# Will this change to a Trainium2 kernel pass its check?

The kernel runs 3 model parts in a row (pe, gru, lumina) on the 8 cores of one Trainium2 chip. It is written with Tile and Bass and kept as a source tree under src/, which a build step joins into one file. The check builds it, runs it in the instruction-level simulator with the race detector on, and compares the outputs with a reference. The source before the change passes.

## The change

~~~diff
--- a/src/common/vectors.py
+++ b/src/common/vectors.py
@@ -33,7 +33,7 @@
     flat = ap[:, :].flatten() if len(ap.shape) == 2 else ap[:]
     return flat.rearrange("(r p) -> r p", p=P)
 def load_early(k, batch):
-    sb, ins, engine = k.sb, k.ins, k.nc.scalar
+    sb, ins, engine = k.sb, k.ins, k.nc.gpsimd
     batch.load(engine, sb.v_ga[:, :], ins["pe_g_a"][:].rearrange("(p c) -> p c", c=8))
     batch.load(engine, sb.v_ba[:, :], ins["pe_b_a"][:].rearrange("(p c) -> p c", c=8))
     for i, name in enumerate(("pe_b_q", "pe_b_k", "pe_b_v")):
--- a/src/pe/attention.py
+++ b/src/pe/attention.py
@@ -5,7 +5,7 @@
 BANKS_MAX, BANKS_SCORE, BANKS_OUT, BANKS_EARLY = banks.of("max")[::2], banks.of("score"), banks.of("out"), banks.of("tile")
 JOBS = [(j, h) for j in range(len(CHUNKS)) for h in range(2)]
 LEAD = 1
-EARLY = 2
+EARLY = 1
 LATER = (1, 3)
 class State:
     def __init__(self, k):
@@ -89,9 +89,9 @@
     maxes = s.maxes
     units = [unit for job in JOBS for unit in units_of(job)]
     later = {}
-    for _ in range(5):
+    for call in p.beside:
         maxes.pop(0)()
-    p.rest()
+        call()
     for _ in range(LEAD):
         maxes.pop(0)()
     for i in range(len(units) + 2 + LATER[-1]):
@@ -101,7 +101,7 @@
             maxes.pop(0)()
         if 2 <= i < len(units) + 2:
             job, t, tiles = units[i - 2]
-            k.pe.after(k.dve, p.values[2] if t + tiles > 8 else None)
+            k.pe.after(k.dve, p.values[min((t + tiles - 1) // 4, 2)])
             value(k, s, job, t, tiles)
             if t + tiles == TILES:
                 later[i + LATER[0]] = lambda job=job: invert(k, s, job)
--- a/src/pe/first.py
+++ b/src/pe/first.py
@@ -1,12 +1,13 @@
-from src.common import banks, rope, tables
+from src.common import banks, rope
+from src.common.warm import warm
 from src.pe import attention, norm, project
 from src.pe.config import CHUNKS, TILES, by_block
 IDLE = {0: 10, 1: 3, 2: 3, 3: 3}
-def blank(k):
-    nc, sb = k.nc, k.sb
-    k.pool.chain(nc.gpsimd.memset(sb.pe_va[:, :, 64:192], 1.0))
-    k.pool.chain(nc.gpsimd.memset(sb.pe_qa[64:128, :, :], 0.0))
-    return k.pool.chain(nc.gpsimd.memset(sb.pe_ka[64:128, :, :], 1.0))
+def blank(k, i):
+    sb, j, h = k.sb, i // 2 % 2, i % 2
+    cols = slice(640 * j, 640 * j + 640)
+    part, value = ((sb.pe_qa[64:128, h, cols], 0.0), (sb.pe_ka[64:128, h, cols], 1.0), (sb.pe_va[:, 5 * h : 5 * h + 5, 64:192], 1.0))[i // 4]
+    return k.pool.chain(k.nc.gpsimd.memset(part, value))
 class First:
     def __init__(self, k, loads):
         self.k, self.loads, self.n, self.p = k, loads, norm.Norm(), project.Chunks()
@@ -15,6 +16,7 @@
         for t in tiles:
             norm.stats(self.k, self.n, t, self.loads.x[t])
             norm.rows(self.k, self.n, t)
+            self.p.blank = blank(self.k, t)
     def scale(self, t):
         norm.scale(self.k, self.n, t)
     def turn(self, t):
@@ -27,8 +29,8 @@
         self.k.pe.after(self.k.dve, self.scaled)
     def product(self, i, which):
         project.product(self.k, self.p, i, CHUNKS[i], which)
-    def value_product(self, i):
-        self.marks[i] = project.value_product(self.k, self.p, i, CHUNKS[i])
+    def value_product(self, i, *tiles):
+        self.marks[i] = project.value_product(self.k, self.p, i, CHUNKS[i], tiles)
     def values(self, i):
         project.values(self.k, self.p, i, CHUNKS[i], self.marks[i], self.bias)
     def spread(self, i):
@@ -41,8 +43,6 @@
         project.turn(self.k, self.p, i, CHUNKS[i], self.tables[i], which, line or self.k.act, bank)
 def run(k, loads):
     f = First(k, loads)
-    f.p.blank = blank(k)
-    tables.use(k, tables.GATES)
     loads.consts.done(k.pe)
     f.stats(0, 1)
     for t in range(3):
@@ -56,6 +56,7 @@
     f.fold()
     f.spread(0)
     f.turn(4)
+    warm(k, project.BANK_SPARE, 5)
     f.scale(5)
     f.stats(6)
     f.ready(0)
@@ -70,41 +71,39 @@
     f.stats(8)
     f.scale(7)
     f.turn(7)
-    f.value_product(0)
+    f.value_product(0, 0, 1, 2, 3)
     f.table(1)
     f.stats(9)
     f.spread(2)
     f.scale(8)
     f.turn(8)
+    f.scale(9)
+    f.rotate(0, 1)
     f.ready(1)
     f.product(1, 1)
-    f.scale(9)
     f.turn(9)
-    f.rotate(0, 1)
     f.rotate(0, 0, line=k.dve)
+    f.product(1, 0)
     f.values(0)
-    f.product(1, 0)
     f.table(2)
     f.rotate(1, 1)
     s = attention.begin(k, f.p, f.n)
     s.early(k, 2)
     f.ready(2)
     f.product(2, 1)
-    s.early(k, 2)
+    f.rotate(1, 0)
+    s.early(k, 1)
+    f.product(2, 0)
     f.rotate(2, 1)
-    f.product(2, 0)
-    s.early(k, 2)
-    f.value_product(1)
-    s.early(k, 2)
-    f.rotate(1, 0)
-    f.values(1)
-    f.value_product(2)
+    s.early(k, 1)
     p = f.p
-    k.norms, p.last, p.angles = f.n, f.marks[2], f.tables[2]
-    def rest():
+    k.norms, p.tables = f.n, f.tables[2]
+    def last():
         k.pe.after(k.act, k.act.n)
         f.rotate(2, 0, project.BANK_SPARE)
+        f.values(1)
+        f.value_product(2, 0, 1)
         f.values(2)
-    p.rest = rest
+    p.beside = (lambda: None, lambda: f.value_product(1, 0, 1), lambda: f.value_product(1, 2, 3), lambda: None, last)
     return p, s
 
--- a/src/pe/layer.py
+++ b/src/pe/layer.py
@@ -17,7 +17,8 @@
     loads = Loads(k)
     load.x_tiles(k, loads.x)
     consts.load(k, loads.consts)
-    load.projection_weights(k, loads.qkv, loads.x[0])
+    tables.use(k, tables.GATES)
+    load.projection_weights(k, loads.qkv)
     vectors.load_early(k, loads.early)
     load.angles(k, loads.angles)
     vectors.load_late(k, loads.late)
@@ -29,7 +30,7 @@
     for key, out, in_ in (*load.output_weights(k), *load.up_weights(k), *load.down_weights(k)[:4]):
         k.stream.push(key, out, in_)
     projected, s = first.run(k, loads)
-    k.pe.after(k.act, projected.angles)
+    k.pe.after(k.act, projected.tables)
     k.cols = vectors.turn(k, loads.late, project.BANK_SPARE)
     silu = mod.condition(k, (k.pool, k.cols))
     attention.run(k, projected, s)
--- a/src/pe/load.py
+++ b/src/pe/load.py
@@ -13,8 +13,7 @@
     mine = x[bass.ds(k.pid, 1)]
     batch.load(nc.sync, sb.pe_xo[:, 0], mine[0:1, 0:8].squeeze(0))
     batch.load(nc.sync, sb.pe_xo[0:32, 1], mine[0:1, 8:10].squeeze(0))
-def projection_weights(k, batch, first):
-    first.done(k.act)
+def projection_weights(k, batch):
     for i, name in enumerate(("pe_w_q", "pe_w_k", "pe_w_v")):
         batch.load(k.nc.scalar, k.sb.w_qkv[:, i], k.ins[name][:, :].rearrange("(p k) n -> p k n", k=8))
 def output_weights(k):
--- a/src/pe/project.py
+++ b/src/pe/project.py
@@ -40,12 +40,12 @@
     before = s.turns.get((i - 2, which))
     k.act.after(k.dve, before.raw if before else None)
     s.raw[i, which] = k.act.mark(nc.scalar.activation(out=sb.pe_qb[:, i % 2, which, 0:n], in_=ps, func=ACT.Identity, bias=sb.v_cqk[:, which : which + 1], scale=1.0))
-def value_product(k, s, i, chunk):
+def value_product(k, s, i, chunk, tiles):
     nc, sb = k.nc, k.sb
     _, _, t0, n, _, _ = chunk
     ps = sb.bank(BANK_V)[:, 0:n]
     k.pe.after(k.dve, s.values.get(i - 1))
-    for t in range(n // P):
+    for t in tiles:
         for c in range(KC):
             at = t0 + t * P
             inst = nc.tensor.matmul(ps[:, t * P : (t + 1) * P], lhsT=sb.pe_hT[:, c, at : at + P], rhs=sb.w_qkv[:, 2, c], start=(c == 0), stop=(c == KC - 1))
~~~

## Review

The change moves loads to another queue, splits the blanking memsets and reorders attention work. What follows from line 80 to line 109 of src/pe/first.py before the change, and what did p.rest, p.last and p.angles carry?

~~~text
$ cat -n src/pe/first.py | sed -n '80,109p'
80	    f.product(1, 1)
81	    f.scale(9)
82	    f.turn(9)
83	    f.rotate(0, 1)
84	    f.rotate(0, 0, line=k.dve)
85	    f.values(0)
86	    f.product(1, 0)
87	    f.table(2)
88	    f.rotate(1, 1)
89	    s = attention.begin(k, f.p, f.n)
90	    s.early(k, 2)
91	    f.ready(2)
92	    f.product(2, 1)
93	    s.early(k, 2)
94	    f.rotate(2, 1)
95	    f.product(2, 0)
96	    s.early(k, 2)
97	    f.value_product(1)
98	    s.early(k, 2)
99	    f.rotate(1, 0)
100	    f.values(1)
101	    f.value_product(2)
102	    p = f.p
103	    k.norms, p.last, p.angles = f.n, f.marks[2], f.tables[2]
104	    def rest():
105	        k.pe.after(k.act, k.act.n)
106	        f.rotate(2, 0, project.BANK_SPARE)
107	        f.values(2)
108	    p.rest = rest
109	    return p, s
~~~

The change also edits src/pe/project.py, where value products and turns carry their waits. Which marks does each of product, value_product, values and turn wait for?

~~~text
$ cat -n src/pe/project.py | sed -n '1,74p'
1	from src.common import banks, rope
2	from src.common.names import ACT, ALU, P
3	from src.pe.config import KC
4	BANK_Q, BANK_K, BANKS_TURN, BANK_V, BANK_SPARE = (banks.of(n) for n in ("q", "k", "pair", "v", "spare"))
5	def fold(k, weights, early):
6	    nc, sb = k.nc, k.sb
7	    weights.done(k.pe)
8	    early.done(k.pe)
9	    ps, pv = sb.bank(BANK_Q), sb.bank(BANK_K)[:, 0:P]
10	    for i in range(2):
11	        for c in range(KC):
12	            nc.tensor.matmul(ps[:, i : i + 1], lhsT=sb.w_qkv[:, i, c], rhs=sb.v_ba[:, c : c + 1], start=(c == 0), stop=False)
13	        inst = nc.tensor.matmul(ps[:, i : i + 1], lhsT=sb.v_bqkv[:, i], rhs=sb.k_ones[0:1, 0:1], start=False, stop=True)
14	    qk = k.pe.mark(inst)
15	    for c in range(KC):
16	        nc.tensor.matmul(pv, lhsT=sb.v_ba[:, c : c + 1].broadcast_to([P, P]), rhs=sb.w_qkv[:, 2, c], start=(c == 0), stop=False)
17	    v = k.pe.mark(nc.tensor.matmul(pv, lhsT=sb.k_ones[0:1, :], rhs=sb.v_bqkv[:, 2], start=False, stop=True))
18	    early.done(k.dve)
19	    gains = k.dve.mark(nc.vector.tensor_copy(sb.v_gaf[:, :], sb.v_ga[:, :]))
20	    k.dve.after(k.pe, qk)
21	    nc.vector.tensor_copy(sb.v_cqk[:, :], ps[:, 0:2])
22	    k.act.after(k.pe, v)
23	    bias = k.act.mark(nc.scalar.copy(sb.pe_cvb[:, :], pv))
24	    k.dve.after(k.pe, v)
25	    k.dve.after(k.dve, gains)
26	    for c in range(KC):
27	        inst = nc.vector.tensor_scalar_mul(sb.w_qkv[:, :, c], sb.w_qkv[:, :, c], sb.v_gaf[:, c : c + 1])
28	    return k.dve.mark(inst), bias
29	class Chunks:
30	    def __init__(self):
31	        self.raw, self.turns, self.values = {}, {}, {}
32	def product(k, s, i, chunk, which):
33	    nc, sb = k.nc, k.sb
34	    _, _, t0, n, _, _ = chunk
35	    ps = sb.bank((BANK_Q, BANK_K)[which])[:, 0:n]
36	    k.pe.after(k.act, s.raw.get((i - 1, which)))
37	    for c in range(KC):
38	        inst = nc.tensor.matmul(ps, lhsT=sb.w_qkv[:, which, c], rhs=sb.pe_hT[:, c, t0 : t0 + n], start=(c == 0), stop=(c == KC - 1))
39	    k.act.after(k.pe, k.pe.mark(inst))
40	    before = s.turns.get((i - 2, which))
41	    k.act.after(k.dve, before.raw if before else None)
42	    s.raw[i, which] = k.act.mark(nc.scalar.activation(out=sb.pe_qb[:, i % 2, which, 0:n], in_=ps, func=ACT.Identity, bias=sb.v_cqk[:, which : which + 1], scale=1.0))
43	def value_product(k, s, i, chunk):
44	    nc, sb = k.nc, k.sb
45	    _, _, t0, n, _, _ = chunk
46	    ps = sb.bank(BANK_V)[:, 0:n]
47	    k.pe.after(k.dve, s.values.get(i - 1))
48	    for t in range(n // P):
49	        for c in range(KC):
50	            at = t0 + t * P
51	            inst = nc.tensor.matmul(ps[:, t * P : (t + 1) * P], lhsT=sb.pe_hT[:, c, at : at + P], rhs=sb.w_qkv[:, 2, c], start=(c == 0), stop=(c == KC - 1))
52	    return k.pe.mark(inst)
53	def turn(k, s, i, chunk, tables, which, line, bank=None):
54	    sb = k.sb
55	    _, _, t0, n, _, _ = chunk
56	    cols, dst = slice(t0, t0 + n), (sb.pe_qa, sb.pe_ka)[which]
57	    k.dve.after(k.act, tables)
58	    before, t1, t2 = s.turns.get((i - 1, which)), sb.pe_t1[:, which, 0:n], sb.pe_t2[:, which, 0:n]
59	    mark = rope.products(k, sb.pe_qb[:, i % 2, which, 0:n], (k.act, s.raw[i, which]), sb.pe_cosT[:, cols], sb.pe_sinT[:, cols], t1, t2, before.turned if before else None)
60	    if before:
61	        before.hold(k.pe)
62	    outs = [(slice(0, 64), dst[0:64, 0, cols], line), (slice(64, 128), dst[0:64, 1, cols], line)]
63	    s.turns[i, which] = rope.add(k, mark, BANKS_TURN[which] if bank is None else bank, n, t1, t2, outs)
64	def values(k, s, i, chunk, mark, bias):
65	    nc, sb = k.nc, k.sb
66	    _, _, t0, n, _, _ = chunk
67	    ps = sb.bank(BANK_V)[:, 0:n].rearrange("p (t f) -> p t f", f=P)
68	    a, tiles = t0 // P, n // P
69	    k.dve.after(k.pe, mark)
70	    k.dve.after(k.act, bias)
71	    for h, at in ((0, 0), (1, 192)):
72	        add = sb.pe_cvb[:, 64 * h : 64 * h + 64].unsqueeze(1).broadcast_to([P, tiles, 64])
73	        inst = nc.vector.tensor_tensor(out=sb.pe_va[:, a : a + tiles, at : at + 64], in0=ps[:, :, 64 * h : 64 * h + 64], in1=add, op=ALU.add)
74	    s.values[i] = k.dve.mark(inst)
~~~

src/pe/project.py showed value_product waiting only for the previous chunk's values mark, and turn waiting for the act table mark. Hazards now named: pe_va, pe_qa and pe_ka read before memset or rotation, lost queue waits. How does src/pe/attention.py order its maxes, scores and values?

~~~text
$ cat -n src/pe/attention.py | sed -n '1,60p'
1	from src.common import banks, softmax, tables
2	from src.common.names import AXIS, P
3	from src.pe.config import CHUNKS, SCALE, TILES
4	PIECES = ((0, 512), (512, 768))
5	BANKS_MAX, BANKS_SCORE, BANKS_OUT, BANKS_EARLY = banks.of("max")[::2], banks.of("score"), banks.of("out"), banks.of("tile")
6	JOBS = [(j, h) for j in range(len(CHUNKS)) for h in range(2)]
7	LEAD = 1
8	EARLY = 2
9	LATER = (1, 3)
10	class State:
11	    def __init__(self, k):
12	        self.max_ring, self.score_ring = softmax.Pass(BANKS_MAX), softmax.Pass(BANKS_SCORE)
13	        self.early_ring = softmax.Pass(BANKS_EARLY)
14	        self.rows, self.scored, self.weighed, self.inverse, self.divided = {}, {}, {}, {}, {}
15	        self.first, self.maxes = [], []
16	        for i, job in enumerate(JOBS):
17	            first, second, finish = max_units(k, self, job, self.early_ring if i < EARLY else self.max_ring)
18	            (self.first if i < EARLY else self.maxes).extend(first)
19	            self.maxes += [*second, finish]
20	    def early(self, k, count):
21	        for _ in range(count):
22	            self.first.pop(0)()
23	def max_units(k, s, job, ring):
24	    sb, nc = k.sb, k.nc
25	    j, h = job
26	    _, _, t0, n, _, _ = CHUNKS[j]
27	    tiles = n // P
28	    def unit(t, i):
29	        k0, width = PIECES[i]
30	        softmax.max_unit(k, (ring, s.max_ring)[i], sb.pe_qa[:, h, t0 + t * P : t0 + (t + 1) * P], sb.pe_ka[:, h], k0, width, sb.pe_m2[:, h, t, i : i + 1])
31	    def finish():
32	        m = sb.pe_m1[:, h, 0:tiles]
33	        k.dve.after(*s.max_ring.read[s.max_ring.count - 1])
34	        mark = k.dve.mark(nc.vector.reduce_max(out=m, in_=sb.pe_m2[:, h, 0:tiles], axis=AXIS.X))
35	        s.rows[job] = softmax.max_rows(k, m, mark, tiles, s.max_ring, sb.pe_qa[64:65, h, t0 : t0 + n], k.dve)
36	    return [lambda t=t: unit(t, 0) for t in range(tiles)], [lambda t=t: unit(t, 1) for t in range(tiles)], finish
37	def units_of(job):
38	    tiles = 512 // CHUNKS[job[0]][3]
39	    return [(job, t, tiles) for t in range(0, TILES, tiles)]
40	def score(k, s, job, t, tiles):
41	    sb, (j, h) = k.sb, job
42	    _, _, t0, n, _, _ = CHUNKS[j]
43	    probs = (sb.pe_PT0, sb.pe_PT1)[h]
44	    if t == 0:
45	        k.pe.after(k.dve, s.rows[job])
46	    free = (k.pe, s.weighed.get((j - 1, h, t + tiles - 1)))
47	    keys = [sb.pe_ka[:, h, u * P : (u + 1) * P] for u in range(t, t + tiles)]
48	    s.scored[job, t] = softmax.score_unit(k, s.score_ring, sb.pe_qa[:, h, t0 : t0 + n], keys, n, SCALE, probs[:, t : t + tiles, 0:n], free)
49	def value(k, s, job, t, tiles):
50	    sb, (j, h) = k.sb, job
51	    n = CHUNKS[j][3]
52	    probs = (sb.pe_PT0, sb.pe_PT1)[h]
53	    if t == 0:
54	        k.pe.after(k.dve, s.divided.get((j - 1, h)))
55	    for u in range(t, t + tiles):
56	        s.weighed[j, h, u] = softmax.value_unit(k, sb.bank(BANKS_OUT[h])[:, 0:n], sb.pe_va[:, u, h * P : h * P + P], probs[:, u, 0:n], s.scored[job, t], u == 0, u == TILES - 1)
57	def invert(k, s, job):
58	    sb, (j, h) = k.sb, job
59	    n = CHUNKS[j][3]
60	    mine, sums = softmax.halves(h == 1)
~~~

Lines 1 to 60 of src/pe/attention.py are printed. How do the remaining lines 60 to 111 run the maxes and the values, and which wait guards pe_va there?

~~~text
$ cat -n src/pe/attention.py | sed -n '60,111p'
60	    mine, sums = softmax.halves(h == 1)
61	    k.act.after(k.pe, s.weighed[j, h, TILES - 1])
62	    k.act.after(k.dve, s.divided.get((j - 1, h)))
63	    k.act.chain(softmax.log(k, sb.pe_ln[mine, 0:n], sb.bank(BANKS_OUT[h])[sums, 0:n]))
64	    s.inverse[job] = k.act.mark(softmax.inverse(k, sb.pe_rl[mine, 0:n], sb.pe_ln[mine, 0:n]))
65	def divide(k, s, job):
66	    sb, (j, h) = k.sb, job
67	    _, _, _, n, each, own = CHUNKS[j]
68	    mine = softmax.halves(h == 1)[0]
69	    src = sb.bank(BANKS_OUT[h])[mine, 0:n].rearrange("p (c w) -> p c w", w=each)
70	    rec = sb.pe_rl[mine, 0:n].rearrange("p (c w) -> p c w", w=each)
71	    k.dve.after(k.act, s.inverse[job])
72	    s.divided[job] = k.dve.mark(k.nc.vector.tensor_mul(sb.pe_mix[mine, :, own : own + each], src, rec))
73	    if h == 1:
74	        k.pool.after(k.dve, s.divided[job])
75	        k.x.scatter(f"mix{j}", sb.pe_mixall[:, :, own : own + each], sb.pe_mix[:, :, own : own + each])
76	def begin(k, p, n):
77	    for which in range(2):
78	        p.turns[0, which].hold(k.pe)
79	    k.pe.after(k.pool, p.blank)
80	    k.pe.after(k.act, n.copied[TILES - 1])
81	    return State(k)
82	def run(k, p, s):
83	    for i in (1, 2):
84	        p.turns[i, 1].hold(k.pe)
85	    for which in range(2):
86	        k.pe.after(k.act, p.raw[2, which])
87	    k.pe.after(*s.early_ring.read[s.early_ring.count - 1])
88	    tables.use(k, tables.ATTENTION)
89	    maxes = s.maxes
90	    units = [unit for job in JOBS for unit in units_of(job)]
91	    later = {}
92	    for _ in range(5):
93	        maxes.pop(0)()
94	    p.rest()
95	    for _ in range(LEAD):
96	        maxes.pop(0)()
97	    for i in range(len(units) + 2 + LATER[-1]):
98	        if i < len(units):
99	            score(k, s, *units[i])
100	        if maxes:
101	            maxes.pop(0)()
102	        if 2 <= i < len(units) + 2:
103	            job, t, tiles = units[i - 2]
104	            k.pe.after(k.dve, p.values[2] if t + tiles > 8 else None)
105	            value(k, s, job, t, tiles)
106	            if t + tiles == TILES:
107	                later[i + LATER[0]] = lambda job=job: invert(k, s, job)
108	                later[i + LATER[1]] = lambda job=job: divide(k, s, job)
109	        if i in later:
110	            later[i]()
111	    return s
~~~

Hazard added: pe_hT and w_qkv are now read later, inside attention.run. Who in src/ still names last, rest, angles or blank of the projection, and where do pe_hT and w_qkv lie?

~~~text
$ grep -rnE '\.last\b|\.rest\b|\.angles\b|pe_hT|w_qkv|\.blank|pe_PT|projected|\.norms' src
src/main.py:19:        self.up_done, self.wo_done, self.down_done, self.cols, self.mod, self.norms, self.send_free = {}, 0, 0, 0, 0, None, 0
src/pe/first.py:13:        self.angles, self.marks, self.tables = rope.Tables(k.sb.pe_angx, project.BANK_SPARE), {}, {}
src/pe/first.py:36:        self.loads.angles.done(self.k.pool)
src/pe/first.py:37:        self.make = self.angles.spread(self.k, [(sb.pe_angn[:, a, c[0] : c[0] + c[1]], by_block(out, c)) for a, out in enumerate((sb.pe_cosT, sb.pe_sinT))])
src/pe/first.py:44:    f.p.blank = blank(k)
src/pe/first.py:103:    k.norms, p.last, p.angles = f.n, f.marks[2], f.tables[2]
src/pe/first.py:108:    p.rest = rest
src/pe/norm.py:40:    dst = sb.pe_hT[:, :, at : at + n].rearrange("p k (c i b) -> p k i c b", c=8, i=blocks)[:, :, t - first]
src/pe/layer.py:14:        self.angles, self.own = Batch(tc, "angles"), Batch(tc, "own")
src/pe/layer.py:22:    load.angles(k, loads.angles)
src/pe/layer.py:31:    projected, s = first.run(k, loads)
src/pe/layer.py:32:    k.pe.after(k.act, projected.angles)
src/pe/layer.py:35:    attention.run(k, projected, s)
src/pe/layer.py:36:    k.sp.after(k.pe, projected.turns[2, 0].turned)
src/pe/layer.py:37:    k.sp.after(k.dve, projected.turns[2, 0].raw)
src/pe/project.py:12:            nc.tensor.matmul(ps[:, i : i + 1], lhsT=sb.w_qkv[:, i, c], rhs=sb.v_ba[:, c : c + 1], start=(c == 0), stop=False)
src/pe/project.py:16:        nc.tensor.matmul(pv, lhsT=sb.v_ba[:, c : c + 1].broadcast_to([P, P]), rhs=sb.w_qkv[:, 2, c], start=(c == 0), stop=False)
src/pe/project.py:27:        inst = nc.vector.tensor_scalar_mul(sb.w_qkv[:, :, c], sb.w_qkv[:, :, c], sb.v_gaf[:, c : c + 1])
src/pe/project.py:38:        inst = nc.tensor.matmul(ps, lhsT=sb.w_qkv[:, which, c], rhs=sb.pe_hT[:, c, t0 : t0 + n], start=(c == 0), stop=(c == KC - 1))
src/pe/project.py:51:            inst = nc.tensor.matmul(ps[:, t * P : (t + 1) * P], lhsT=sb.pe_hT[:, c, at : at + P], rhs=sb.w_qkv[:, 2, c], start=(c == 0), stop=(c == KC - 1))
src/pe/plan.py:6:    ("w_qkv", W_QKV, (P, 3, 8, P), BF, "start", "qkv"),
src/pe/plan.py:12:    ("pe_hT", A0, (P, 8, 1280), BF, "start", "qkv"),
src/pe/plan.py:27:    ("pe_PT0", A0, (P, 10, 512), BF, "att", "att"),
src/pe/plan.py:28:    ("pe_PT1", A0 + 10240, (P, 10, 512), BF, "att", "att"),
src/pe/attention.py:43:    probs = (sb.pe_PT0, sb.pe_PT1)[h]
src/pe/attention.py:52:    probs = (sb.pe_PT0, sb.pe_PT1)[h]
src/pe/attention.py:79:    k.pe.after(k.pool, p.blank)
src/pe/attention.py:94:    p.rest()
src/pe/load.py:19:        batch.load(k.nc.scalar, k.sb.w_qkv[:, i], k.ins[name][:, :].rearrange("(p k) n -> p k n", k=8))
src/gru/layer.py:18:        self.k, self.g, self.small, self.blank = k, steps.Steps(), small, state.blank(k)
src/gru/layer.py:21:            state.first(self.k, self.g, self.small, self.blank)
src/gru/layer.py:22:        self.last = mark
src/gru/layer.py:32:    steps.run(k, g, entry.last, {0: start, 4: beside((angles, fold.shift)), 5: seed}, fills)
src/schedule.py:22:        ones, folded, y0_rows = enter.blank(k), fold.Fold(k), mlp.RowsOf(k, y)
src/schedule.py:36:        enter.blank_rows(k)
src/lumina/project.py:22:        inst = nc.tensor.matmul(ps, lhsT=sb.l_w_qkv[:, c, i * P : (i + 1) * P], rhs=sb.l_nall[:, :, c], start=False, stop=(c == XC - 1), skip_group_check=True)
src/lumina/project.py:42:            inst = nc.tensor.matmul(rows, lhsT=sb.l_nall[:, 4 * t + i, c], rhs=sb.l_w_qkv[:, c, 384:576], start=False, stop=(c == XC - 1), skip_group_check=True)
src/lumina/plan.py:7:    ("l_w_qkv", W0, (P, 12, 576), BF, "down", "l_qkv"),
src/lumina/fold.py:18:        inst = k.nc.scalar.activation(out=self.first[c][:, :], in_=k.sb.l_w_qkv[:, c], func=ACT.Copy, scale=k.sb.l_g1[:, c : c + 1])
src/lumina/fold.py:28:                inst = k.nc.tensor.matmul(out, lhsT=lhs, rhs=sb.l_w_qkv[:, c, at : at + n], start=c < 4, stop=c >= KC - 4, skip_group_check=True)
(43 lines in all)
~~~

The plan of this phase sets where its tensors lie. Which sections and offsets does src/pe/plan.py give to the tensors that the change touches, and which of them share bytes?

~~~text
$ cat -n src/pe/plan.py | sed -n '1,45p'
1	from src.common.names import BF, F32, P
2	W_QKV, W_O, W_UP, W_DN, A0 = 4096, 10240, 26624, 92160, 157696
3	X_TILES = W_DN + 45056
4	DN_HEAD = 16
5	ROWS = (
6	    ("w_qkv", W_QKV, (P, 3, 8, P), BF, "start", "qkv"),
7	    ("w_o", W_O, (P, 8, 1024), BF, "start", "wo"),
8	    ("w_up", W_UP, (P, 8, 8, 512), BF, "start", "up"),
9	    ("w_dn", W_DN, (P, DN_HEAD, 1024), BF, "start", "down"),
10	    ("w_dn_tail", W_DN + DN_HEAD * 2048, (P, 32 - DN_HEAD, 1024), BF, "att", "down"),
11	    ("pe_x", X_TILES, (P, 10, 1024), BF, "start", "qkv"),
12	    ("pe_hT", A0, (P, 8, 1280), BF, "start", "qkv"),
13	    ("pe_hn", W_DN + 32768, (P, 4, 1024), BF, "start", "qkv"),
14	    ("pe_qb", A0 + 20736, (P, 2, 2, 512), BF, "start", "qkv"),
15	    ("pe_t1", A0 + 26624, (P, 2, 512), BF, "start", "qkv"),
16	    ("pe_t2", W_DN + 40960, (P, 2, 512), BF, "start", "qkv"),
17	    ("pe_cvb", A0 + 28672, (P, P), F32, "start", "qkv"),
18	    ("pe_qa", A0 + 29184, (P, 2, 1280), BF, "start", "att"),
19	    ("pe_ka", A0 + 34304, (P, 2, 1280), BF, "start", "att"),
20	    ("pe_va", A0 + 39424, (P, 10, 256), BF, "start", "att"),
21	    ("pe_cosT", A0 + 44544, (P, 1280), BF, "start", "qkv"),
22	    ("pe_sinT", A0 + 47104, (P, 1280), BF, "start", "qkv"),
23	    ("pe_mixall", A0 + 49664, (P, 8, 160), BF, "start", "wo"),
24	    ("v_bqkv", A0 + 53504, (1, 3, P), BF, "start", "qkv"),
25	    ("pe_angn", A0 + 52224, (P, 2, 10, 32), BF, "start", "qkv"),
26	    ("pe_angx", W_DN + 43008, (P, 8, 2, 32, 2), BF, "start", "qkv"),
27	    ("pe_PT0", A0, (P, 10, 512), BF, "att", "att"),
28	    ("pe_PT1", A0 + 10240, (P, 10, 512), BF, "att", "att"),
29	    ("pe_m2", A0 + 20480, (P, 2, 4, 2), F32, "att", "att"),
30	    ("pe_m1", A0 + 20608, (P, 2, 4), BF, "att", "att"),
31	    ("pe_ln", A0 + 20672, (P, 512), F32, "att", "att"),
32	    ("pe_rl", A0 + 22720, (P, 512), F32, "att", "att"),
33	    ("pe_mix", A0 + 24768, (P, 8, 160), BF, "att", "wo"),
34	    ("pe_xo", A0 + 44544, (P, 2, 1024), BF, "att", "att"),
35	    ("pe_xT", A0 + 52224, (P, 8, 160), BF, "att", "wo"),
36	    ("pe_x2", A0, (P, 8, 160), F32, "wo", "down"),
37	    ("pe_x2b", A0 + 5120, (P, 8, 160), BF, "wo", "wo"),
38	    ("pe_c", A0 + 7680, (P, 8, 160), F32, "wo", "wo"),
39	    ("pe_sq", A0 + 12800, (P, 8, 160), BF, "wo", "wo"),
40	    ("pe_h2", A0 + 15360, (P, 8, 160), BF, "wo", "up"),
41	    ("pe_rstd", A0 + 17920, (P, 2, 160), F32, "wo", "wo"),
42	    ("pe_hid", A0 + 29184, (P, 32, 160), BF, "up", "down"),
43	    ("pe_y0", A0 + 19200, (P, 8, 160), BF, "down", "l_att"),
44	    ("pe_y0n", A0 + 21760, (P, 2, 1024), BF, "down", "l_qkv"),
45	)
~~~

The loads decide the queues that the change moves. What does src/pe/layer.py load and push around first.run, and what runs between first.run and attention.run?

~~~text
$ cat -n src/pe/layer.py | sed -n '1,67p'
1	from src.common import banks, consts, tables, vectors
2	from src.common.lines import Batch
3	from src.common.warm import warm
4	from src.gru import layer as gru_layer
5	from src.lumina import layer as lumina_layer
6	from src.lumina import load as lumina_load
7	from src.lumina import mod
8	from src.pe import attention, first, load, mlp, output, project
9	from src.pe.config import TILES
10	class Loads:
11	    def __init__(self, k):
12	        tc = k.tc
13	        self.early, self.late, self.consts, self.qkv = (Batch(tc, n) for n in ("early", "late", "consts", "qkv"))
14	        self.angles, self.own = Batch(tc, "angles"), Batch(tc, "own")
15	        self.x = [Batch(tc, f"x{t}") for t in range(TILES)]
16	def start(k):
17	    loads = Loads(k)
18	    load.x_tiles(k, loads.x)
19	    consts.load(k, loads.consts)
20	    load.projection_weights(k, loads.qkv, loads.x[0])
21	    vectors.load_early(k, loads.early)
22	    load.angles(k, loads.angles)
23	    vectors.load_late(k, loads.late)
24	    return loads
25	def run(k):
26	    nc, sb = k.nc, k.sb
27	    loads = start(k)
28	    loads.x[TILES - 1].done(k.sp)
29	    for key, out, in_ in (*load.output_weights(k), *load.up_weights(k), *load.down_weights(k)[:4]):
30	        k.stream.push(key, out, in_)
31	    projected, s = first.run(k, loads)
32	    k.pe.after(k.act, projected.angles)
33	    k.cols = vectors.turn(k, loads.late, project.BANK_SPARE)
34	    silu = mod.condition(k, (k.pool, k.cols))
35	    attention.run(k, projected, s)
36	    k.sp.after(k.pe, projected.turns[2, 0].turned)
37	    k.sp.after(k.dve, projected.turns[2, 0].raw)
38	    load.own_rows(k, loads.own)
39	    for key, out, in_ in (*load.down_weights(k)[4:], *lumina_load.mod_weights(k)[:1]):
40	        k.stream.push(key, out, in_)
41	    warm(k, attention.BANKS_SCORE[1], 12)
42	    mod_loads = lumina_load.mod_weights(k)
43	    k.x.arrived(k.sp, "mix2")
44	    for (key, out, in_), free in zip(mod_loads[1:3], ((k.pe, s.weighed[2, 1, 9]), (k.dve, s.divided[2, 1]))):
45	        k.stream.push(key, out, in_, [free])
46	    x_mark = output.own_transposed(k, loads.own, (s.max_ring.read[s.max_ring.count - 1],) * 2)
47	    k.stream.push(*mod_loads[3], [(k.dve, x_mark)])
48	    def idle(i):
49	        if i == 0:
50	            k.pe.after(k.dve, s.divided[2, 1])
51	            mod.columns(k, silu, (6, 7))
52	            warm(k, banks.of("warm_wo"), 4)
53	        else:
54	            k.mod = mod.columns(k, silu, (0, 1, 2, 3, 4, 5, 8))
55	            warm(k, banks.of("warm_wo"), 4)
56	    h2 = output.run(k, x_mark, s, idle)
57	    tables.use(k, tables.GELU)
58	    act, x2_mark = mlp.up(k, h2, (mod.BANK, mod.send(k, k.mod, h2)))
59	    tables.use(k, tables.GATES)
60	    for line in (k.act, k.dve):
61	        k.x.departed(line, k.x.sent)
62	    gru_layer.prefetch(k, lumina_load.projection_weights(k))
63	    lumina_layer.prefetch_early(k)
64	    k.gains = mod.gains(k)
65	    entry = gru_layer.Entry(k, gru_layer.small_loads(k, [(k.pe, k.wo_done)]))
66	    angles = lumina_layer.Angles(k)
67	    return mlp.down(k, act, x2_mark, entry.chunk), entry, angles
~~~

The attention pass calls softmax.max_unit, score_unit and max_rows. Which engine reads each ring slot in src/common/softmax.py, and which waits protect a slot before its next use?

~~~text
$ cat -n src/common/softmax.py | sed -n '1,52p'
1	from src.common.names import ACT, AXIS, P
2	class Pass:
3	    def __init__(self, banks):
4	        self.banks, self.count, self.written, self.read = banks, 0, {}, {}
5	    def take(self, k):
6	        u = self.count
7	        self.count += 1
8	        if u >= len(self.banks):
9	            k.pe.after(*self.read[u - len(self.banks)])
10	        return u, self.banks[u % len(self.banks)]
11	def max_unit(k, ring, q, keys, k0, n, out):
12	    nc = k.nc
13	    u, bank = ring.take(k)
14	    ps = k.sb.bank(bank, -(-n // 512))
15	    for at in range(0, n, 512):
16	        m = min(512, n - at)
17	        inst = nc.tensor.matmul(ps[:, at : at + m], lhsT=q, rhs=keys[:, k0 + at : k0 + at + m], start=True, stop=True)
18	    ring.written[u] = k.pe.mark(inst)
19	    k.dve.after(k.pe, ring.written[u])
20	    ring.read[u] = (k.dve, k.dve.mark(nc.vector.reduce_max(out=out, in_=ps[:, 0:n], axis=AXIS.X)))
21	def max_rows(k, m, mark, count, ring, q_row, copier):
22	    nc = k.nc
23	    u, bank = ring.take(k)
24	    ps = k.sb.bank(bank)[64:65, 0 : count * P]
25	    k.pe.after(k.dve, mark)
26	    for i in range(count):
27	        inst = nc.tensor.matmul(ps[:, i * P : (i + 1) * P], lhsT=m[:, i : i + 1], rhs=k.sb.k_minus[:, :], start=True, stop=True)
28	    ring.written[u] = k.pe.mark(inst)
29	    copier.after(k.pe, ring.written[u])
30	    copy = nc.scalar.copy if copier is k.act else nc.vector.tensor_copy
31	    ring.read[u] = (copier, copier.mark(copy(q_row, ps)))
32	    return ring.read[u][1]
33	def score_unit(k, ring, q, keys, n, scale, probs, probs_free):
34	    nc = k.nc
35	    u, bank = ring.take(k)
36	    ps = k.sb.bank(bank)[:, 0 : len(keys) * n].rearrange("p (t n) -> p t n", n=n)
37	    for t, tile in enumerate(keys):
38	        inst = nc.tensor.matmul(ps[:, t], lhsT=tile, rhs=q, start=True, stop=True)
39	    ring.written[u] = k.pe.mark(inst)
40	    k.act.after(k.pe, ring.written[u])
41	    k.act.after(*probs_free)
42	    ring.read[u] = (k.act, k.act.mark(nc.scalar.activation(out=probs, in_=ps, func=ACT.Exp, scale=scale)))
43	    return ring.read[u][1]
44	def value_unit(k, out, values, probs, probs_mark, first, last):
45	    k.pe.after(k.act, probs_mark)
46	    return k.pe.mark(k.nc.tensor.matmul(out, lhsT=values, rhs=probs, start=first, stop=last))
47	def halves(odd):
48	    return (slice(64, 128), slice(0, 64)) if odd else (slice(0, 64), slice(64, 128))
49	def log(k, out, sums):
50	    return k.nc.scalar.activation(out=out, in_=sums, func=ACT.Ln)
51	def inverse(k, out, logs):
52	    return k.nc.scalar.activation(out=out, in_=logs, func=ACT.Exp, scale=-1.0)
~~~

src/pe/layer.py line 36 makes sp wait for turns[2, 0] alone, and the change puts the last value product behind that turn, so its reads of w_qkv and pe_hT lose this cover. Where does mod_weights write: which tensors does src/lumina/load.py name?

~~~text
$ cat -n src/lumina/load.py | sed -n '1,25p'
1	def rows(k, name):
2	    return k.ins[name][:, :].rearrange("(k p) n -> p k n", p=128)
3	def projection_weights(k):
4	    ins, sb = k.ins, k.sb
5	    q, key, v = rows(k, "lumina_w_q"), rows(k, "lumina_w_k"), rows(k, "lumina_w_v")
6	    parts = ((0, q[:, :, 0:128]), (128, key[:, :, 0:128]), (256, q[:, :, 128:192]), (320, key[:, :, 128:192]), (384, v))
7	    return [(f"l_qkv{i}", sb.l_w_qkv[:, :, at : at + src.shape[2]], src) for i, (at, src) in enumerate(parts)]
8	def output_weights(k):
9	    w, sb = k.ins["lumina_w_o"], k.sb
10	    return [("l_w_o0", sb.l_w_o[:, 0], w[0:128, :]), ("l_w_o1", sb.l_w_o[0:64, 1], w[128:192, :])]
11	def mod_weights(k):
12	    sb, src = k.sb, rows(k, "lumina_w_mod")
13	    parts = ((sb.l_w_mod1, 768, 256), (sb.l_w_mod0, 0, 640), (sb.l_w_mod2, 640, 128), (sb.l_w_mod3, 1024, 128))
14	    return [(f"l_mod{i}", dst[:, :, :], src[:, :, at : at + n]) for i, (dst, at, n) in enumerate(parts)]
15	def mlp_weights(k):
16	    sb, out = k.sb, []
17	    for key, dst, name in (("l_gate", sb.l_w_gate, "lumina_w_gate"), ("l_up", sb.l_w_up, "lumina_w_up")):
18	        src = rows(k, name)
19	        out.append((key, [(dst[:, c], src[:, c]) for c in range(src.shape[1])]))
20	    src = rows(k, "lumina_w_down")
21	    out.append(("l_down", [(sb.l_w_down[:, c, at : at + 512], src[:, c, at : at + 512]) for c in range(src.shape[1]) for at in range(0, 1536, 512)]))
22	    return out
23	def angles(k, batch):
24	    for i, name in enumerate(("lumina_cos", "lumina_sin")):
25	        batch.load(k.nc.gpsimd, k.sb.l_angn[:, i], k.ins[name][:, :].rearrange("(t p) d -> p t d", p=128))
~~~

The tensors loaded by mod_weights have their places in the plan of lumina. Which bytes do they take, and do they meet w_qkv at 4096 to 10240 or pe_hT at 157696 to 178176?

~~~text
$ cat -n src/lumina/plan.py | sed -n '1,77p'
1	from src.common.names import BF, F32, P
2	from src.pe.plan import A0, W_DN
3	W0 = 68608
4	V0 = 4096
5	L0, L1 = A0, A0 + 29184 + 18048
6	ROWS = (
7	    ("l_w_qkv", W0, (P, 12, 576), BF, "down", "l_qkv"),
8	    ("l_w_o", W0 + 13824, (P, 2, 1536), BF, "down", "l_wo"),
9	    ("l_w_mod0", A0 + 29184, (P, 12, 640), BF, "wo", "wo"),
10	    ("l_w_mod3", A0 + 44544, (P, 12, 128), BF, "wo", "wo"),
11	    ("l_w_mod1", 4096, (P, 12, 256), BF, "att", "wo"),
12	    ("l_w_mod2", A0 + 20736, (P, 12, 128), BF, "wo", "wo"),
13	    ("l_w_gate", W0 + 47616, (P, 12, 512), BF, "gru", "l_ff"),
14	    ("l_w_up", W0 + 59904, (P, 12, 512), BF, "gru", "l_ff"),
15	    ("l_w_down", W0 + 72192, (P, 4, 1536), BF, "gru", "l_down"),
16	    ("l_silu", 3264, (P, 12), BF, "start", "wo"),
17	    ("l_modown", 3296, (P, 9), F32, "start", "gru"),
18	    ("l_mod", 3360, (P, 8, 9), F32, "start", "end"),
19	    ("l_g1", 3648, (P, 12), F32, "start", "end"),
20	    ("l_g2", 3712, (P, 12), F32, "start", "end"),
21	    ("l_th", 3776, (P, 12), F32, "start", "gru"),
22	    ("l_c0", 3872, (P, 12), F32, "start", "gru"),
23	    ("l_nT", L0 + 1536, (P, 6, 32), BF, "l_in", "l_in"),
24	    ("l_cx", L0 + 1920, (P, 6, 32), F32, "l_in", "l_in"),
25	    ("l_sqx", L0 + 2688, (P, 6, 32), BF, "l_in", "l_in"),
26	    ("l_rx", L0 + 3072, (P, 2, 32), F32, "l_in", "l_in"),
27	    ("l_nall", L0 + 7680, (P, 8, 6, 32), BF, "up", "l_qkv"),
28	    ("l_sh", 3936, (P, 12), BF, "start", "end"),
29	    ("l_brow", W0 + 22272, (P, 576), BF, "gru", "l_qkv"),
30	    ("l_f0", L0 + 5120, (P, 576), F32, "gru", "l_in"),
31	    ("l_f1", L0 + 10752, (P, 576), F32, "gru", "l_in"),
32	    ("l_f2", L0 + 13056, (P, 576), F32, "gru", "l_in"),
33	    ("l_f3", L0 + 15360, (P, 576), F32, "gru", "l_in"),
34	    ("l_f4", L0 + 52480, (P, 576), F32, "gru", "l_in"),
35	    ("l_f5", W0 + 19968, (P, 576), F32, "gru", "l_in"),
36	    ("l_xT", L1, (P, 6, 32), BF, "l_in", "l_wo"),
37	    ("l_angx", W0 + 84480, (P, 8, 2, 32, 2), BF, "gru", "l_in"),
38	    ("l_angn", L0 + 7424, (P, 2, 2, 32), BF, "up", "l_in"),
39	    ("l_cosT", W0 + 86784, (P, 256), BF, "gru", "l_qkv"),
40	    ("l_sinT", W0 + 87296, (P, 256), BF, "gru", "l_qkv"),
41	    ("l_recv", V0, (P, 8, 384), BF, "l_in", "l_down"),
42	    ("l_h2all", V0 + 6144, (P, 8, 12, 32), BF, "l_in", "l_ff"),
43	    ("l_sq", V0 + 18432, (P, 3, 256), BF, "l_qkv", "l_qkv"),
44	    ("l_rs", V0 + 19968, (P, 3, 256), F32, "l_qkv", "l_qkv"),
45	    ("l_ln", V0 + 23040, (P, 3, 256), F32, "l_qkv", "l_qkv"),
46	    ("l_qg", V0 + 26112, (P, 3, 256), BF, "l_qkv", "l_qkv"),
47	    ("l_t1", V0 + 27648, (P, 3, 256), BF, "l_qkv", "l_qkv"),
48	    ("l_t2", V0 + 29184, (P, 3, 256), BF, "l_qkv", "l_qkv"),
49	    ("l_qa", W_DN + 19456, (P, 3, 256), BF, "gru", "l_att"),
50	    ("l_ka", W_DN + 20992, (P, 3, 256), BF, "gru", "l_att"),
51	    ("l_va", W_DN + 22528, (P, 2, 3, 128), BF, "gru", "l_att"),
52	    ("l_PT", V0 + 35328, (P, 3, 2, 256), BF, "l_att", "l_att"),
53	    ("l_lnr", V0 + 38400, (P, 2, 256), F32, "l_att", "l_att"),
54	    ("l_rl", V0 + 40448, (P, 2, 256), F32, "l_att", "l_att"),
55	    ("l_m2", V0 + 42496, (P, 6), BF, "l_att", "l_att"),
56	    ("l_mix", V0 + 42528, (P, 2, 256), BF, "l_in", "l_wo"),
57	    ("l_send", V0 + 43552, (P, 8, 12, 32), BF, "l_wo", "l_down"),
58	    ("l_x2", V0 + 18432, (P, 12, 32), F32, "l_wo", "l_down"),
59	    ("l_x2b", V0 + 19968, (P, 12, 32), BF, "l_wo", "l_wo"),
60	    ("l_c", V0 + 20736, (P, 12, 32), F32, "l_wo", "l_wo"),
61	    ("l_sq2", V0 + 22272, (P, 12, 32), BF, "l_wo", "l_wo"),
62	    ("l_rstd", V0 + 23040, (P, 2, 32), F32, "l_wo", "l_wo"),
63	    ("l_h2", V0 + 23296, (P, 12, 32), BF, "l_wo", "l_wo"),
64	    ("l_hid", V0 + 24064, (P, 4, 256), BF, "l_ff", "l_down"),
65	    ("l_sg", V0 + 26112, (P, 2, 256), F32, "l_ff", "l_ff"),
66	    ("l_c2", V0 + 28160, (P, 12, 32), F32, "l_down", "l_down"),
67	    ("l_y", V0 + 29696, (P, 12, 32), BF, "l_down", "end"),
68	    ("l_yn", V0 + 30464, (32, 1536), BF, "l_down", "end"),
69	)
70	AFTER_TRUNK = ("l_recv", "l_h2all", "l_PT", "l_lnr", "l_rl", "l_m2", "l_send", "l_x2", "l_x2b", "l_c", "l_sq2", "l_rstd", "l_h2", "l_hid", "l_sg", "l_c2", "l_y", "l_yn", "g_yT")
71	def trunk_use(rows):
72	    return [row[0] for row in rows if row[0] not in AFTER_TRUNK]
73	HEADS_USE = ("k_mats", "k_minus", "pe_y0", "g_hT", "g_w_o", "g_b_o", "g_yT", "l_qa", "l_ka", "l_va", "l_m2", "l_PT", "l_lnr", "l_rl", "l_mix", "l_w_o", "l_send", "l_recv")
74	MIDDLE_USE = ("k_mats", "k_eps", "g_yT", "g_y1", "l_mod", "l_g2", "l_recv", "l_x2", "l_xT", "l_x2b", "l_c", "l_sq2", "l_rstd", "l_h2", "l_h2all")
75	TAIL_USE = (
76	    "k_mats", "l_mod", "l_recv", "l_x2", "l_h2all", "l_w_gate", "l_w_up", "l_w_down", "l_sg", "l_hid", "l_send", "l_c2", "l_y", "l_yn",
77	)
~~~

Pushed weights go through k.stream. Does src/common/stream.py wait for the free pairs alone, and on which engine does it issue?

~~~text
$ cat -n src/common/stream.py | sed -n '1,30p'
1	LANES = 6
2	class Stream:
3	    def __init__(self, tc, sp):
4	        self.sp = sp
5	        self.sems = [tc.alloc_semaphore(f"stream_{i}") for i in range(LANES)]
6	        self.count = 0
7	        self.at = {}
8	    def push(self, key, out, in_, free=(), most=LANES):
9	        i, lane = self.count, self.count % LANES
10	        if i >= most:
11	            self.arrived(self.sp, i - most)
12	        for line, mark in free:
13	            self.sp.after(line, mark)
14	        self.sp.e.dma_start(out=out, in_=in_).then_inc(self.sems[lane], 16)
15	        self.at[key] = i
16	        self.count += 1
17	    def pieces(self, key, parts, free=(), most=LANES):
18	        for i, (out, in_) in enumerate(parts):
19	            self.push((key, i), out, in_, free, most)
20	        self.at[key] = self.count - 1, len(parts)
21	    def wait(self, line, key):
22	        last, count = self.at[key] if isinstance(self.at[key], tuple) else (self.at[key], 1)
23	        for i in range(max(last - count + 1, last - LANES + 1), last + 1):
24	            self.arrived(line, i)
25	    def arrived(self, line, i):
26	        lane, value = i % LANES, 16 * (i // LANES + 1)
27	        name = f"stream_{lane}"
28	        if line.seen.get(name, 0) < value:
29	            line.e.wait_ge(self.sems[lane], value)
30	            line.seen[name] = value
~~~

The lines showed l_w_mod1 at 4096 with 6144 bytes, the same bytes as w_qkv, pushed at src/pe/layer.py lines 39 and 40 without a free pair. For a push without a free pair, the stream waits only for an older arrival on sp. Which other waits in src/ stand on sp between attention.run and that push?

~~~text
$ grep -rnE 'k\.sp\b|self\.sp\b|sp\.after|l_w_mod1|nc\.sync' src
src/main.py:17:        self.pool, self.sp = Line(tc, nc.gpsimd, "pool"), Line(tc, nc.sync, "sp")
src/main.py:18:        self.stream, self.x = Stream(tc, self.sp), Exchange(tc, nc)
src/pe/layer.py:28:    loads.x[TILES - 1].done(k.sp)
src/pe/layer.py:36:    k.sp.after(k.pe, projected.turns[2, 0].turned)
src/pe/layer.py:37:    k.sp.after(k.dve, projected.turns[2, 0].raw)
src/pe/layer.py:43:    k.x.arrived(k.sp, "mix2")
src/pe/load.py:6:        batches[t].load(k.nc.sync, k.sb.pe_x[:, t], k.ins["pe_x"][t * 128 : (t + 1) * 128, :])
src/pe/load.py:9:        batch.load(k.nc.sync, k.sb.pe_angn[:, i], k.ins[name][:, :].rearrange("(t p) d -> p t d", p=128))
src/pe/load.py:14:    batch.load(nc.sync, sb.pe_xo[:, 0], mine[0:1, 0:8].squeeze(0))
src/pe/load.py:15:    batch.load(nc.sync, sb.pe_xo[0:32, 1], mine[0:1, 8:10].squeeze(0))
src/schedule.py:52:            out.arrived(k, k.sp)
src/schedule.py:53:        k.x.arrived(k.sp, "h2b")
src/schedule.py:61:        y2.arrived(k, k.sp)
src/common/stream.py:4:        self.sp = sp
src/common/stream.py:11:            self.arrived(self.sp, i - most)
src/common/stream.py:13:            self.sp.after(line, mark)
src/common/stream.py:14:        self.sp.e.dma_start(out=out, in_=in_).then_inc(self.sems[lane], 16)
src/common/results.py:22:            k.nc.sync.dma_start(out=dst[i], in_=src[i], cond=k.pid < 1)
src/common/vectors.py:42:    ins, engine = k.ins, k.nc.sync
src/lumina/plan.py:11:    ("l_w_mod1", 4096, (P, 12, 256), BF, "att", "wo"),
src/lumina/mod.py:19:    w, key, at = {5: (sb.l_w_mod2, "l_mod2", 0), 6: (sb.l_w_mod1, "l_mod0", 0), 7: (sb.l_w_mod1, "l_mod0", 1), 8: (sb.l_w_mod3, "l_mod3", 0)}.get(
src/lumina/load.py:13:    parts = ((sb.l_w_mod1, 768, 256), (sb.l_w_mod0, 0, 640), (sb.l_w_mod2, 640, 128), (sb.l_w_mod3, 1024, 128))
~~~

The sp lines showed no wait between line 37 and the push beyond old stream arrivals. The one hazard left firing is the DMA into l_w_mod1 against the last value product's read of w_qkv; the detector's rule for order was not read. Does the check report that pair?

## Verdict

1. The change moves value_product(2) from src/pe/first.py line 101 into last, behind rotate(2, 0) and values(1). It reads w_qkv (src/pe/project.py line 51), at 4096, 3*8*128*2 = 6144 bytes.
2. l_w_mod1 also starts at 4096, 12*256*2 = 6144 bytes (src/lumina/plan.py line 11). src/pe/layer.py lines 39 and 40 push it after attention.run without a free pair.
3. Before, sp waited for turns[2, 0].turned (line 36), which stood behind value_product(2) on pe. Now the product follows that mark. Line 37 waits for raw, a still earlier dve mark; stream.py line 11 waits for an old arrival. Nothing read orders the DMA write behind these pe reads: this fires.
4. pe_PT0 and pe_PT1 over pe_hT: closed, act waits for a score's pe mark behind the product (softmax.py line 40).
5. pe_va, pe_qa, pe_ka blanks: closed by attention.py line 79. rotate(1, 0): closed by the act.n wait kept in last.
6. EARLY = 1: four first units, popped by three early calls (2, 1 and 1); after the five pops beside the calls, job 1 needs 9 pops, and 11 are made before its score.
7. The gpsimd queue for early vectors: fold waits for its batch; the queue's own limits stay open, likely harmless.

Forecast: data race.

## The check

~~~text
tile_stack_pe_gru_lumina.py: 47 modules, 2040 lines
E   concourse.bass_interp.WorkerRaceCondition: Worker process crashed during simulation: 1 (exit code 1), 2 (exit code 1), 3 (exit code 1), 4 (exit code 1), 5 (exit code 1), 6 (exit code 1), 7 (exit code 1), 8 (exit code 1)
E   Worker 1 raised bass_rust.RaceCondition: Serialization hazard (Pool instruction with Q7 core 4 writing SBUF partitions 64-79 then Pool instruction with Q7 core 0 writing SBUF partitions 64-79): the earlier instruction is Pool instruction #16 and engine Pool is only synchronized with Pool instructions through #15 when the current instruction issues; two Q7 cores both reading, or both writing, the same 16 SBUF partitions at the same time can corrupt data and hang the Pool engine (seen on trn2 hardware). Make the Pool engine wait for the earlier instruction's completion before it issues the current one.
E   Earlier instruction:
E   I-316 :  PL TensorTensor wait:S[line_pool]>=2 out=[dt.float32@timed_kernel/v_rs_116_set:[[3, 128], [1, 1]]] in=[dt.float32@timed_kernel/v_rs_116_set:[[3, 128], [1, 1]], dt.float32@timed_kernel/k_neghalf_103_set:[[1, 128], [1, 1]]] op=AluOpType.pow  update:S[line_pool]++1 layer=timed_kernel
E   Current instruction:
E   I-317 :  PL Memset out=[dt.bfloat16@timed_kernel/pe_qa_129_set+163840:[[2560, 64], [1, 640]]] mode=Const constant=0  update:S[line_pool]++1 layer=timed_kernel
E   (The other workers' errors are in this exception's `raised`, and on stderr.)
1 failed
~~~

## Finding the cause

The output names I-316, the pow of inverse_root, and I-317, a pe_qa memset on 64 partitions that starts without a wait; it did not show the pair around l_w_mod1. Which pairs of instructions do the other seven workers name in check.log?

~~~text
$ grep -rnE 'raised|I-[0-9]+ :|RaceCondition:|Serialization' check.log
30:bass_rust.RaceCondition: Serialization hazard (Pool instruction with Q7 core 4 writing SBUF partitions 64-79 then Pool instruction with Q7 core 0 writing SBUF partitions 64-79): the earlier instruction is Pool instruction #16 and engine Pool is only synchronized with Pool instructions through #15 when the current in
32:I-316 :  PL TensorTensor wait:S[line_pool]>=2 out=[dt.float32@timed_kernel/v_rs_116_set:[[3, 128], [1, 1]]] in=[dt.float32@timed_kernel/v_rs_116_set:[[3, 128], [1, 1]], dt.float32@timed_kernel/k_neghalf_103_set:[[1, 128], [1, 1]]] op=AluOpType.pow  update:S[line_pool]++1 layer=timed_kernel
34:I-317 :  PL Memset out=[dt.bfloat16@timed_kernel/pe_qa_129_set+163840:[[2560, 64], [1, 640]]] mode=Const constant=0  update:S[line_pool]++1 layer=timed_kernel
48:bass_rust.RaceCondition: Serialization hazard (Pool instruction with Q7 core 4 writing SBUF partitions 64-79 then Pool instruction with Q7 core 0 writing SBUF partitions 64-79): the earlier instruction is Pool instruction #16 and engine Pool is only synchronized with Pool instructions through #15 when the current in
50:I-316 :  PL TensorTensor wait:S[line_pool]>=2 out=[dt.float32@timed_kernel/v_rs_116_set:[[3, 128], [1, 1]]] in=[dt.float32@timed_kernel/v_rs_116_set:[[3, 128], [1, 1]], dt.float32@timed_kernel/k_neghalf_103_set:[[1, 128], [1, 1]]] op=AluOpType.pow  update:S[line_pool]++1 layer=timed_kernel
52:I-317 :  PL Memset out=[dt.bfloat16@timed_kernel/pe_qa_129_set+163840:[[2560, 64], [1, 640]]] mode=Const constant=0  update:S[line_pool]++1 layer=timed_kernel
66:bass_rust.RaceCondition: Serialization hazard (Pool instruction with Q7 core 4 writing SBUF partitions 64-79 then Pool instruction with Q7 core 0 writing SBUF partitions 64-79): the earlier instruction is Pool instruction #16 and engine Pool is only synchronized with Pool instructions through #15 when the current in
68:I-316 :  PL TensorTensor wait:S[line_pool]>=2 out=[dt.float32@timed_kernel/v_rs_116_set:[[3, 128], [1, 1]]] in=[dt.float32@timed_kernel/v_rs_116_set:[[3, 128], [1, 1]], dt.float32@timed_kernel/k_neghalf_103_set:[[1, 128], [1, 1]]] op=AluOpType.pow  update:S[line_pool]++1 layer=timed_kernel
70:I-317 :  PL Memset out=[dt.bfloat16@timed_kernel/pe_qa_129_set+163840:[[2560, 64], [1, 640]]] mode=Const constant=0  update:S[line_pool]++1 layer=timed_kernel
84:bass_rust.RaceCondition: Serialization hazard (Pool instruction with Q7 core 4 writing SBUF partitions 64-79 then Pool instruction with Q7 core 0 writing SBUF partitions 64-79): the earlier instruction is Pool instruction #16 and engine Pool is only synchronized with Pool instructions through #15 when the current in
86:I-316 :  PL TensorTensor wait:S[line_pool]>=2 out=[dt.float32@timed_kernel/v_rs_116_set:[[3, 128], [1, 1]]] in=[dt.float32@timed_kernel/v_rs_116_set:[[3, 128], [1, 1]], dt.float32@timed_kernel/k_neghalf_103_set:[[1, 128], [1, 1]]] op=AluOpType.pow  update:S[line_pool]++1 layer=timed_kernel
[cut]
~~~

The pe_qa memset named in the message did not wait for the pow that pool issued just before it. Which other instructions does pool issue with gpsimd in the first phase, and does each carry a mark, so that a wait on k.pool.n covers it?

~~~text
$ grep -rnE 'gpsimd\.|inverse_root' src
src/pe/first.py:10:    return k.pool.chain(k.nc.gpsimd.memset(part, value))
src/pe/norm.py:20:    k.pool.chain(nc.gpsimd.tensor_scalar_add(rs, sb.v_mv[:, slot, 1:2], EPS))
src/pe/norm.py:21:    s.roots[t] = k.pool.mark(consts.inverse_root(k, rs, 1))
src/gru/state.py:32:    return k.pool.chain(k.nc.gpsimd.memset(k.sb.g_hT[:, :, :, :], 0.0))
src/common/consts.py:26:    nc.gpsimd.memset(sb.k_neghalf[:, :], -0.5)
src/common/consts.py:27:    nc.gpsimd.memset(sb.k_32th[:, :], 1 / 32)
src/common/consts.py:29:        inst = nc.gpsimd.memset(sb.k_eps[:, i : i + 1], eps)
src/common/consts.py:34:def inverse_root(k, x, n, rows=P):
src/common/consts.py:35:    return k.nc.gpsimd.tensor_tensor(out=x, in0=x, in1=k.sb.k_neghalf[0:rows, :].broadcast_to([rows, n]), op=ALU.pow)
src/common/rope.py:14:                spread = k.pool.mark(nc.gpsimd.tensor_copy(self.wide[:, 4 * i : 4 * i + n, h], src))
src/common/vectors.py:56:    nc.gpsimd.tensor_mul(sb.v_bols[:, :], col(k, "pe_b_o", 0, 8), col(k, "pe_ls_a", 0, 8))
src/common/vectors.py:57:    return k.pool.chain(nc.gpsimd.tensor_mul(sb.v_bdls[:, :], col(k, "pe_b_down", 0, 8), col(k, "pe_ls_m", 0, 8)))
src/common/exchange.py:10:        self.nc.gpsimd.remote_dma_broadcast_einops(dst, src, sem, self.left, **pattern)
src/common/exchange.py:11:        self.sent += self.nc.gpsimd.remote_dma_broadcast_local_sem_inc
src/lumina/mod.py:14:    k.pool.chain(nc.gpsimd.tensor_mul(sb.l_c0[:, :], sb.l_th[:, :], cond))
src/lumina/mod.py:15:    k.pool.chain(nc.gpsimd.tensor_add(sb.l_c0[:, :], sb.l_c0[:, :], cond))
src/lumina/mod.py:16:    return k.pool.mark(nc.gpsimd.tensor_scalar_mul(sb.l_silu[:, :], sb.l_c0[:, :], 0.5))
src/lumina/enter.py:43:    k.pool.mark(k.nc.gpsimd.memset(k.sb.l_mix[64:128, 1], 0.0))
src/lumina/enter.py:48:    nc.gpsimd.memset(sb.l_qa[64:128, :, :], 0.0)
src/lumina/enter.py:49:    k.pool.chain(nc.gpsimd.memset(sb.l_ka[64:128, :, :], 1.0))
src/lumina/enter.py:50:    k.pool.chain(nc.gpsimd.memset(sb.l_va[:, :, :, :], 1.0))
src/lumina/enter.py:51:    return k.pool.mark(nc.gpsimd.memset(sb.l_w_o[64:128, 1], 0.0))
~~~

The list of gpsimd calls is printed alongside. What do lines 1 to 50 of the changed src/pe/first.py hold around blank and stats, so that whole lines can be replaced there?

~~~text
$ cat -n src/pe/first.py | sed -n '1,50p'
1	from src.common import banks, rope
2	from src.common.warm import warm
3	from src.pe import attention, norm, project
4	from src.pe.config import CHUNKS, TILES, by_block
5	IDLE = {0: 10, 1: 3, 2: 3, 3: 3}
6	def blank(k, i):
7	    sb, j, h = k.sb, i // 2 % 2, i % 2
8	    cols = slice(640 * j, 640 * j + 640)
9	    part, value = ((sb.pe_qa[64:128, h, cols], 0.0), (sb.pe_ka[64:128, h, cols], 1.0), (sb.pe_va[:, 5 * h : 5 * h + 5, 64:192], 1.0))[i // 4]
10	    return k.pool.chain(k.nc.gpsimd.memset(part, value))
11	class First:
12	    def __init__(self, k, loads):
13	        self.k, self.loads, self.n, self.p = k, loads, norm.Norm(), project.Chunks()
14	        self.angles, self.marks, self.tables = rope.Tables(k.sb.pe_angx, project.BANK_SPARE), {}, {}
15	    def stats(self, *tiles):
16	        for t in tiles:
17	            norm.stats(self.k, self.n, t, self.loads.x[t])
18	            norm.rows(self.k, self.n, t)
19	            self.p.blank = blank(self.k, t)
20	    def scale(self, t):
21	        norm.scale(self.k, self.n, t)
22	    def turn(self, t):
23	        norm.turn(self.k, self.n, t, banks.of("tile"), project.BANK_SPARE, IDLE.get(t, 0))
24	    def fold(self):
25	        self.scaled, self.bias = project.fold(self.k, self.loads.qkv, self.loads.early)
26	    def ready(self, i):
27	        self.k.pe.after(self.k.act, self.bias)
28	        self.k.pe.after(self.k.act, self.n.copied[min(4 * i + 3, TILES - 1)])
29	        self.k.pe.after(self.k.dve, self.scaled)
30	    def product(self, i, which):
31	        project.product(self.k, self.p, i, CHUNKS[i], which)
32	    def value_product(self, i, *tiles):
33	        self.marks[i] = project.value_product(self.k, self.p, i, CHUNKS[i], tiles)
34	    def values(self, i):
35	        project.values(self.k, self.p, i, CHUNKS[i], self.marks[i], self.bias)
36	    def spread(self, i):
37	        sb, c = self.k.sb, CHUNKS[i]
38	        self.loads.angles.done(self.k.pool)
39	        self.make = self.angles.spread(self.k, [(sb.pe_angn[:, a, c[0] : c[0] + c[1]], by_block(out, c)) for a, out in enumerate((sb.pe_cosT, sb.pe_sinT))])
40	    def table(self, i):
41	        self.tables[i] = self.make()
42	    def rotate(self, i, which, bank=None, line=None):
43	        project.turn(self.k, self.p, i, CHUNKS[i], self.tables[i], which, line or self.k.act, bank)
44	def run(k, loads):
45	    f = First(k, loads)
46	    loads.consts.done(k.pe)
47	    f.stats(0, 1)
48	    for t in range(3):
49	        f.scale(t)
50	        f.turn(t)
~~~

Lines 1 to 50 of the changed src/pe/first.py are printed alongside. Do lines 28 to 44 of the changed src/pe/layer.py still make sp wait for turns[2, 0] alone ahead of the push of l_mod0?

~~~text
$ cat -n src/pe/layer.py | sed -n '28,44p'
28	    loads = start(k)
29	    loads.x[TILES - 1].done(k.sp)
30	    for key, out, in_ in (*load.output_weights(k), *load.up_weights(k), *load.down_weights(k)[:4]):
31	        k.stream.push(key, out, in_)
32	    projected, s = first.run(k, loads)
33	    k.pe.after(k.act, projected.tables)
34	    k.cols = vectors.turn(k, loads.late, project.BANK_SPARE)
35	    silu = mod.condition(k, (k.pool, k.cols))
36	    attention.run(k, projected, s)
37	    k.sp.after(k.pe, projected.turns[2, 0].turned)
38	    k.sp.after(k.dve, projected.turns[2, 0].raw)
39	    load.own_rows(k, loads.own)
40	    for key, out, in_ in (*load.down_weights(k)[4:], *lumina_load.mod_weights(k)[:1]):
41	        k.stream.push(key, out, in_)
42	    warm(k, attention.BANKS_SCORE[1], 12)
43	    mod_loads = lumina_load.mod_weights(k)
44	    k.x.arrived(k.sp, "mix2")
~~~

Pool's list shows that the one instruction left between a rows add and a blank is the pow of src/pe/norm.py line 21, marked but not waited for. src/pe/layer.py lines 37 and 38 still give sp no wait behind the last value product. Does the check pass once both orders are restored?

The message names I-316, the pow on v_rs over 128 partitions (src/pe/norm.py line 21), and I-317, the pe_qa memset over 64 partitions (src/pe/first.py line 10). Two Q7 cores write partitions 64 to 79 without a wait, because line 21 only marks the pow. The change set it off by moving blank into stats, directly behind rows; before, the chained memsets preceded the first pow of rows. A second gap of the same change, not yet named by a message: value_product(2) now follows turns[2, 0].turned on pe, so src/pe/layer.py lines 37 and 38 no longer hold the DMA into l_w_mod1 behind the reads of w_qkv on the same bytes. values[2] is a dve mark behind that product and behind raw.

~~~diff
--- a/src/pe/layer.py
+++ b/src/pe/layer.py
@@ -35,7 +35,7 @@
     silu = mod.condition(k, (k.pool, k.cols))
     attention.run(k, projected, s)
     k.sp.after(k.pe, projected.turns[2, 0].turned)
-    k.sp.after(k.dve, projected.turns[2, 0].raw)
+    k.sp.after(k.dve, projected.values[2])
     load.own_rows(k, loads.own)
     for key, out, in_ in (*load.down_weights(k)[4:], *lumina_load.mod_weights(k)[:1]):
         k.stream.push(key, out, in_)
--- a/src/pe/norm.py
+++ b/src/pe/norm.py
@@ -18,7 +18,7 @@
     rs = sb.v_rs[:, slot : slot + 1]
     k.pool.after(k.dve, s.stats[t])
     k.pool.chain(nc.gpsimd.tensor_scalar_add(rs, sb.v_mv[:, slot, 1:2], EPS))
-    s.roots[t] = k.pool.mark(consts.inverse_root(k, rs, 1))
+    s.roots[t] = k.pool.chain(consts.inverse_root(k, rs, 1))
 def scale(k, s, t):
     nc, sb, slot = k.nc, k.sb, t % 3
     k.dve.after(k.pool, s.roots[t])
~~~

The check likely passes: each blank then waits for the pow before it, each blank is itself chained before the next rows, and sp waits for values(2) on dve, which waits for the last value product, before the DMA into l_w_mod1.

~~~text
tile_stack_pe_gru_lumina.py: 47 modules, 2040 lines
Relative error of output 0 in the simulator: 2.944e-03
Relative error of output 1 in the simulator: 4.073e-03
Relative error of output 2 in the simulator: 4.554e-03
1 passed
~~~

The fix was run again with one part left out at a time (lines of the changed kernel):
- src/pe/layer.py:38: needed; without it: E   concourse.bass_interp.WorkerRaceCondition: Worker process crashed during simulation: 1 (exit code 1), 2 (exit code 1), 3 (exit code 1), 4 (exit code 1), 5 (exit code 1), 6 (exit code 1), 7 (exit c
- src/pe/norm.py:21: needed; without it: E   concourse.bass_interp.WorkerRaceCondition: Worker process crashed during simulation: 1 (exit code 1), 2 (exit code 1), 3 (exit code 1), 4 (exit code 1), 5 (exit code 1), 6 (exit code 1), 7 (exit c

## Why

The change put blank behind norm.rows in stats. On pool, the pe_qa memset over partitions 64 to 127 then followed the pow on v_rs, which src/pe/norm.py line 21 marked without a wait; the printed RaceCondition entries name that pair. Both repairs together passed; without the chain on that line the run raced again. Without src/pe/layer.py line 38 it raced too: in the source, value_product(2), which reads w_qkv, had moved behind turns[2, 0], on which sp waited before loading l_w_mod1 over those bytes. Both outputs are cut before their pairs, so this second mechanism rests on the source.

In the original and passing versions, each pe_qa and pe_ka blank followed a chained pool instruction, and sp loaded l_w_mod1 after waiting for a mark behind value_product(2); dropping either order failed.

Read before the verdict: src/pe/first.py:80-109, src/pe/project.py:1-74, src/pe/attention.py:1-60, src/pe/attention.py:60-111, src/pe/plan.py:1-45, src/pe/layer.py:1-67, src/common/softmax.py:1-52, src/lumina/load.py:1-25, src/lumina/plan.py:1-77, src/common/stream.py:1-30.
